# Will this change to a Trainium2 kernel pass its check?

The kernel runs 3 model parts in a row (loftr, citri, dsdec) on the 8 cores of one Trainium2 chip. It is written with Tile and Bass and kept as a source tree under src/, which a build step joins into one file. The check builds it, runs it in the instruction-level simulator with the race detector on, and compares the outputs with a reference. The source before the change passes.

## The change

~~~diff
--- a/src/citri/plan.py
+++ b/src/citri/plan.py
@@ -4,9 +4,9 @@
     "qpad whose "
 )
 PAIR = (
-    "ident gb2 h3p hidp psend wup wdown wgate wupg wuk wukT lat0 lat1 lat2 latT "
+    "ident gb2 h3p hidp psend wup wdown wgate wupg wuk wukT lat0 lat1 latT "
 )
 DOWN = (
-    "ones5 ident y0o vc2 hid2 precv wdown yT ysum ysb wsq lat3 lat4 lat5 latT "
+    "ones5 ident y0o vc2 hid2 precv wdown yT ysum ysb wsq lat2 lat3 lat4 latT "
 )
 
--- a/src/dsdec/plan.py
+++ b/src/dsdec/plan.py
@@ -1,6 +1,6 @@
 WQ, WUK, LAT, ROT, WGATE, WUV, WO, WUP, WDOWN = 9, 10, 11, 17, 18, 19, 23, 24, 25
 GATE = (
-    "ident ones5 eps e2r sq sqb vc2 gl wex yT y0o y1T y1r x3f x3 x3q xg vc3 r3 r3c ones10 wq3 wkv qn qr turn wukT rot rotT wgate "
+    "ident ones5 eps e2r sq sqb vc2 gl wex yT y0o y1T y1r x3f x3 x3q xg vc3 r3 r3c ones10 wq3 wkv qn qr turn wukT lat5 latT rot rotT wgate "
 )
 ATTEND = (
     "ones5 ident eps qall qpad kvall latn lsq gc krt turn latT rotT P smx PT whose pn PTn lat0 lat1 lat2 lat3 lat4 lat5 ctxT wuv0 wuv1 wuv2 "
--- a/src/schedule.py
+++ b/src/schedule.py
@@ -82,7 +82,7 @@
     with section(k, "pair", "01234567", plan2.PAIR):
         n = vectors.pads(k, n)
         n = cache.keys(k, n, 4)
-        n = cache.latents(k, n, 0, ((5, 6, 0), (7, 4, 0), (5, 6, 2)))
+        n = cache.latents(k, n, 0, ((5, 6, 0), (7, 4, 0)))
         n = up.run(k, n, False)
         n = down.partial(k, n)
         close(k, n, "pair")
@@ -95,7 +95,7 @@
     with section(k, "down", "01234567", plan2.DOWN, ("gate", 3, a.e2s[:])):
         n = down.own(k, n)
         n = gate.squeeze(k, n, k.mark.gate)
-        n = cache.latents(k, n, 3, ((3, 4, 0), (5, 6, 0), (1, 2, 0)))
+        n = cache.latents(k, n, 2, ((3, 4, 0), (5, 6, 0), (1, 2, 0)))
         consts.warm(k, 7, 16)
         close(k, n, "down")
     return n
@@ -114,6 +114,7 @@
         for sem, value in ((k.act, q.act), (k.dve, q.dve), (k.mark.qs, 2)):
             k.nc.tensor.wait_ge(sem, value)
         n = d = out2.rest(k, n)
+        n = cache.latents(k, n, 5, ((2, 5, 0),))
         n = cache.rotary(k, n, (7, 3, 4))
         n = out2.turn(k, n, o.pool, d.dve)
         close(k, n, "gate")
~~~

## Review

The change moves the latent chunk lat2 from pair to down, and lat5 from down to gate, where it runs after out2.rest. Where are latents, lat tiles and latT named across src?

~~~text
$ grep -rnE 'latents|latT|"lat|LAT|lat[0-9]' src
src/citri/plan.py:3:    "ones10 vc2 diag wup wdown wsq wex vr3 vc3 csb cs turn ub mu2 c2 c2q rs3 gb2 hid2 wq3 wkv wuk lat0 lat1 lat2 lat3 lat4 lat5 rot qs "
src/citri/plan.py:7:    "ident gb2 h3p hidp psend wup wdown wgate wupg wuk wukT lat0 lat1 lat2 latT "
src/citri/plan.py:10:    "ones5 ident y0o vc2 hid2 precv wdown yT ysum ysb wsq lat3 lat4 lat5 latT "
src/schedule.py:85:        n = cache.latents(k, n, 0, ((5, 6, 0), (7, 4, 0), (5, 6, 2)))
src/schedule.py:98:        n = cache.latents(k, n, 3, ((3, 4, 0), (5, 6, 0), (1, 2, 0)))
src/common/arena.py:36:    ("kvs", [48, 72], BF), ("kvall", [6, 8, 72], BF), ("latn", [6, 576], BF), ("lsq", [6, 4], F32), ("krt", [64, 6], BF),
src/common/arena.py:55:DIAGB = [("latT", [128, 6, 4, 513], BF)]
src/common/arena.py:56:OWN = [("wq3", [128, 16, 384], BF), ("wsq", [128, 8, 128], BF), ("wex", [128, 1024], BF), *((f"lat{b}", [128, 4, 512], BF) for b in range(6)), ("rot", [128, 6, 4, 64], BF),
src/common/arena.py:58:LATE = [("wdown3", [128, 24, 256], BF)]
src/common/arena.py:83:    put("late", g, LATE, 12288)
src/common/arena.py:92:        self.lat, self.wuv = [getattr(self, f"lat{b}") for b in range(6)], [getattr(self, f"wuv{b}") for b in range(4)]
src/dsdec/latent.py:22:    nc.vector.tensor_copy(a.latT[:, :, :, NEW], a.bf(0)[:, 0:24].rearrange("p (c b) -> p b c", c=4)).then_inc(k.dve, 1)
src/dsdec/plan.py:1:WQ, WUK, LAT, ROT, WGATE, WUV, WO, WUP, WDOWN = 9, 10, 11, 17, 18, 19, 23, 24, 25
src/dsdec/plan.py:6:    "ones5 ident eps qall qpad kvall latn lsq gc krt turn latT rotT P smx PT whose pn PTn lat0 lat1 lat2 lat3 lat4 lat5 ctxT wuv0 wuv1 wuv2 "
src/dsdec/cache.py:2:from src.dsdec.plan import LAT, ROT, WUK
src/dsdec/cache.py:11:def latents(k, n, first, banks):
src/dsdec/cache.py:19:                stream.wait(nc.tensor, k, LAT + b)
src/dsdec/cache.py:26:                copy(a.latT[:, b, 2 * h:2 * h + 2, at:at + 256], src[:, :, s * 256:s * 256 + 256]).then_inc(sem, 1)
src/dsdec/scores.py:16:            keys = a.latT[:, b, c, at:at + m] if c < 4 else a.rotT[:, b, at:at + m]
~~~

The grep placed latents in src/dsdec/cache.py at line 11, called at lines 85 and 98 of src/schedule.py, and latT in DIAGB of src/common/arena.py. Which banks, semaphores and queue waits does cache.py use for each chunk?

~~~text
$ cat -n src/dsdec/cache.py | sed -n '1,60p'
1	from src.common import stream
2	from src.dsdec.plan import LAT, ROT, WUK
3	from src.common import transposes
4	def keys(k, n, bank):
5	    nc, a = k.nc, k.a
6	    stream.wait(nc.tensor, k, WUK)
7	    transposes.turn(k, bank, ((a.wuk[:, c, h, :], h * 512 + c * 128) for h in range(2) for c in range(4))).then_inc(k.pe, 1)
8	    nc.vector.wait_ge(k.pe, n.pe + 1)
9	    nc.vector.tensor_copy(a.wukT[:].rearrange("p h c -> p (h c)"), a.bf(bank)).then_inc(k.dve, 1)
10	    return n._replace(pe=n.pe + 1, dve=n.dve + 1)
11	def latents(k, n, first, banks):
12	    nc, a = k.nc, k.a
13	    for i, (*pair, left) in enumerate(banks):
14	        b = first + i
15	        for h in range(2):
16	            bank = a.bf(pair[h])
17	            nc.tensor.wait_ge(*((k.dve, n.dve + left) if h else (k.act, n.act + left)))
18	            if h == 0:
19	                stream.wait(nc.tensor, k, LAT + b)
20	            cols = [slice(128 * (2 * h + c), 128 * (2 * h + c) + 128) for c in range(2)]
21	            transposes.turn(k, pair[h], ((a.lat[b][:, j, cols[c]], c * 512 + j * 128) for c in range(2) for j in range(4))).then_inc(k.pe, 1)
22	            engine, copy, sem = ((nc.scalar, nc.scalar.copy, k.act), (nc.vector, nc.vector.tensor_copy, k.dve))[h]
23	            engine.wait_ge(k.pe, n.pe + 2 * i + h + 1)
24	            src = bank.rearrange("p (c s) -> p c s", c=2)
25	            for s, at in ((0, 0), (1, 257)):
26	                copy(a.latT[:, b, 2 * h:2 * h + 2, at:at + 256], src[:, :, s * 256:s * 256 + 256]).then_inc(sem, 1)
27	    m = len(banks)
28	    return n._replace(pe=n.pe + 2 * m, act=n.act + 2 * m, dve=n.dve + 2 * m)
29	def rotary(k, n, banks):
30	    nc, a = k.nc, k.a
31	    stream.wait(nc.tensor, k, ROT)
32	    for i in range(3):
33	        bank = a.bf(banks[i])
34	        transposes.turn(k, banks[i], ((a.rot[:, 2 * i + b, j, :], b * 512 + j * 128) for b in range(2) for j in range(4))).then_inc(k.pe, 1)
35	        engine, copy, sem = ((nc.scalar, nc.scalar.copy, k.act) if i == 1 else (nc.vector, nc.vector.tensor_copy, k.dve))
36	        engine.wait_ge(k.pe, n.pe + i + 1)
37	        src = bank[0:64, :].rearrange("p (b s) -> p b s", b=2)
38	        for s, at in ((0, 0), (1, 257)):
39	            copy(a.rotT[:, 2 * i:2 * i + 2, at:at + 256], src[:, :, s * 256:s * 256 + 256]).then_inc(sem, 1)
40	    return n._replace(pe=n.pe + 3, act=n.act + 2, dve=n.dve + 4)
~~~

Lines 11 to 28 showed each chunk turned in two banks, the first bank copied by the scalar engine and the second by the vector engine, with PE waits on act and dve counts. What surrounds both moved chunks in src/schedule.py?

~~~text
$ cat -n src/schedule.py | sed -n '1,80p'
1	from src.citri import conv, down, gate, pair, up
2	from src.citri import load as load2
3	from src.citri import norm as norm2
4	from src.citri import out as out2
5	from src.citri import plan as plan2
6	from src.common import consts, rows, stream
7	from src.common.kernel import START
8	from src.common.sections import close, section, solo
9	from src.dsdec import cache, context, final, latent, scores, vectors, weights
10	from src.dsdec import down as down3
11	from src.dsdec import load as load3
12	from src.dsdec import mlp as mlp3
13	from src.dsdec import oproj as oproj3
14	from src.dsdec import plan as plan3
15	from src.dsdec import query as query3
16	from src.loftr import kv, load, mlp, norm, oproj, out, query, state
17	from src.loftr import plan as plan1
18	def first(k):
19	    with section(k, "state", "01234567", plan1.STATE, ("state", 4, k.a.ssend[:])):
20	        load.start(k)
21	        n = consts.fixed(k, START)
22	        k.nc.tensor.wait_ge(k.dve, 1)
23	        consts.warm(k, 3, 60)
24	        n = h = norm.first(k, n)
25	        n = p = kv.project(k, n, 0, h)
26	        n = h = norm.second(k, n)
27	        n = kv.counts(k, n)
28	        n = kv.activate(k, n, 0, p.pe)
29	        n = p = kv.project(k, n, 1, h)
30	        n = kv.activate(k, n, 1, p.pe)
31	        n = kv.state(k, n, k.mark.state)
32	        n = query.project(k, n)
33	        n = load2.taps(k, n)
34	        n = load2.columns(k, n)
35	        n = load.columns(k, n)
36	        n = consts.means(k, n)
37	        n = state.blank(k, n)
38	        consts.warm(k, 3, 24)
39	        close(k, n, "state")
40	    return n
41	def second(k, n):
42	    a = k.a
43	    with section(k, "dense", "01234567", plan1.DENSE + plan2.DENSE,
44	                 ("h3", 1, a.h3[:]), ("y0r", 1, a.y0r[:])):
45	        stream.behind(k, 1)
46	        n = vectors.columns(k, n)
47	        n = mlp.bias(k, n)
48	        n = norm2.bias(k, n)
49	        n = conv.diagonals(k, n, range(8))
50	        n = state.total(k, n)
51	        n = query.mix(k, n)
52	        n = o = oproj.run(k, n)
53	        n = mlp.norm(k, n)
54	        n = mlp.up(k, n)
55	        n = vectors.turn(k, n)
56	        n = mlp.down(k, n)
57	        stream.run(k, plan1.WMUP, load.weights(k, "w_mup", "w_mdown"))
58	        stream.run(k, plan2.WUP, load2.second(k, o.pe))
59	        n = conv.edges(k, n)
60	        load3.latent(k)
61	        n = c = conv.run(k, n)
62	        n = r = out.turn(k, n)
63	        n = vectors.blank(k, n)
64	        n = norm2.run(k, n, c.pe)
65	        k.nc.vector.wait_ge(k.dve, n.dve)
66	        k.nc.vector.nop().then_inc(k.mark.h3, 1)
67	        n = up.run(k, n, True)
68	        n = out.copy(k, n, r.pe)
69	        k.nc.vector.wait_ge(k.dve, n.dve)
70	        k.nc.vector.nop().then_inc(k.mark.y0r, 1)
71	        stream.run(k, plan3.WQ, load3.second(k))
72	        close(k, n, "dense")
73	    k.tc.no_sync_barrier()
74	    return n
75	def half(k, n):
76	    a = k.a
77	    pair.norm(k)
78	    with solo(k, "rows0", k.y0[:, :], a.y0r[:]):
79	        rows.send(k, out.places(k, k.y0), k.far.y0, k.sent.y0)
80	        k.nc.gpsimd.nop().then_inc(k.mark.rows0, 1)
~~~

Lines 1 to 80 stop before the latents calls, which the first grep printed at lines 85 and 98. What do the pair, down and gate sections of src/schedule.py hold, and in which order do out2.rest, cache.rotary and out2.turn run?

~~~text
$ cat -n src/schedule.py | sed -n '80,159p'
80	        k.nc.gpsimd.nop().then_inc(k.mark.rows0, 1)
81	    k.tc.no_sync_barrier()
82	    with section(k, "pair", "01234567", plan2.PAIR):
83	        n = vectors.pads(k, n)
84	        n = cache.keys(k, n, 4)
85	        n = cache.latents(k, n, 0, ((5, 6, 0), (7, 4, 0), (5, 6, 2)))
86	        n = up.run(k, n, False)
87	        n = down.partial(k, n)
88	        close(k, n, "pair")
89	    k.tc.no_sync_barrier()
90	    pair.parts(k, n)
91	    with solo(k, "y0", k.y0[:, :], k.a.y0r[:]):
92	        rows.keep(k, out.places(k, k.y0), k.own.y0)
93	        rows.landed(k, k.y0, k.far.y0, 3, (k.own.y0, 48), k.mark.y0)
94	    rows.store(k, k.y0, k.outs[0])
95	    with section(k, "down", "01234567", plan2.DOWN, ("gate", 3, a.e2s[:])):
96	        n = down.own(k, n)
97	        n = gate.squeeze(k, n, k.mark.gate)
98	        n = cache.latents(k, n, 3, ((3, 4, 0), (5, 6, 0), (1, 2, 0)))
99	        consts.warm(k, 7, 16)
100	        close(k, n, "down")
101	    return n
102	def third(k, n):
103	    a = k.a
104	    with section(k, "gate", "01234567", plan3.GATE, ("kvs", 1, a.kvs[:]), ("qs", 2, a.qs[:])):
105	        stream.behind(k, 2)
106	        stream.run(k, plan3.WGATE, load3.third(k))
107	        n = gate.excite(k, n)
108	        n = o = out2.own(k, n)
109	        consts.warm(k, 0, 22)
110	        n = gate.forward(k, n)
111	        n = query3.norm(k, n)
112	        n = q = query3.project(k, n, k.mark.kvs)
113	        n = query3.absorb(k, n, k.mark.qs)
114	        for sem, value in ((k.act, q.act), (k.dve, q.dve), (k.mark.qs, 2)):
115	            k.nc.tensor.wait_ge(sem, value)
116	        n = d = out2.rest(k, n)
117	        n = cache.rotary(k, n, (7, 3, 4))
118	        n = out2.turn(k, n, o.pool, d.dve)
119	        close(k, n, "gate")
120	    return n
121	def fourth(k, n):
122	    with section(k, "attend", "01234567", plan3.ATTEND, ("mixs", 1, k.a.mixs[:])):
123	        stream.behind(k, 3)
124	        stream.run(k, plan3.WUV, load3.fourth(k))
125	        n = p = scores.pack(k, n)
126	        n = final.blank(k, n)
127	        k.nc.tensor.wait_ge(k.act, p.act)
128	        k.nc.tensor.wait_ge(k.dve, p.dve)
129	        n = a = scores.scores(k, n, 0, 1)
130	        n = b = scores.scores(k, n, 1, 1)
131	        n = latent.run(k, n)
132	        k.nc.tensor.wait_ge(k.dve, n.dve)
133	        n = c = scores.scores(k, n, 0, 0)
134	        n = d = scores.scores(k, n, 1, 0)
135	        shifted = []
136	        for t, counts in enumerate(((a.pe, c.pe), (b.pe, d.pe))):
137	            n = weights.shift(k, n, t, counts)
138	            shifted.append(n.dve)
139	        scaled = []
140	        for t in range(2):
141	            n = w = weights.powers(k, n, t, shifted[t])
142	            n = weights.divide(k, n, t, w.act)
143	            n = weights.new(k, n, t)
144	            scaled.append(n.dve)
145	        for t in range(2):
146	            n = weights.turn(k, n, t, scaled[t])
147	        n = context.context(k, n)
148	        n = context.mix(k, n, k.mark.mixs)
149	        consts.warm(k, 3, 24)
150	        close(k, n, "attend")
151	    return n
152	def run(k):
153	    n = first(k)
154	    state.gather(k)
155	    stream.release(k)
156	    n = second(k, n)
157	    n = half(k, n)
158	    gate.gather(k)
159	    stream.release(k)
~~~

The schedule lines showed stream.behind, stream.run and stream.release around the sections. What does src/common/stream.py do in these functions and in wait?

~~~text
$ grep -rnE '.*' src/common/stream.py
1:from src.common.kernel import RING
2:def run(k, first, loads):
3:    sp = k.nc.sync
4:    for i, (out, src, credits) in enumerate(loads, first):
5:        if i >= RING:
6:            sp.wait_ge(k.ring[i % RING], 16 * (i // RING))
7:        for sem, value in credits:
8:            sp.wait_ge(sem, value)
9:        sp.dma_start(out=out, in_=src).then_inc(k.ring[i % RING], 16)
10:def landed(k, i):
11:    return k.ring[i % RING], 16 * (i // RING + 1)
12:def wait(engine, k, i):
13:    engine.wait_ge(*landed(k, i))
14:def release(k):
15:    k.tc.no_sync_barrier()
16:    k.nc.gpsimd.nop().then_inc(k.go, 1)
17:    k.tc.no_sync_barrier()
18:def behind(k, i):
19:    k.nc.sync.wait_ge(k.go, i)
~~~

The stream lines import RING from src/common/kernel.py without its value. What do kernel.py lines set for RING, START, the semaphores and the marks?

~~~text
$ grep -rnE '.*' src/common/kernel.py
1:from collections import namedtuple
2:from types import SimpleNamespace
3:from src.common.arena import Arena
4:from src.common.ops import BF
5:Counts = namedtuple("Counts", "pe act dve pool")
6:START = Counts(0, 0, 0, 0)
7:RING = 8
8:SMALL = "gains taps citri dsdec edge x0 x1 loftr keys values issued latent"
9:SECTIONS = "state dense pair down gate attend project mlp final"
10:MARKS = "state gate kvs qs mixs os hid3 pair y0 rows0 y0r h3 parts rows1 y1 out0 out1 out2 out3"
11:ROWS = "y0 y1 fs"
12:class Kernel:
13:    def __init__(self, tc, ins, outs):
14:        def sems(kind, names, **options):
15:            return SimpleNamespace(**{n: tc.alloc_semaphore(f"{kind}_{n}", **options) for n in names.split()})
16:        self.tc, self.nc, self.ins, self.outs = tc, tc.nc, ins, outs
17:        self.a = Arena(tc.nc)
18:        self.pe, self.act, self.dve, self.pool = (tc.alloc_semaphore(f"at_{n}") for n in Counts._fields)
19:        self.ring = [tc.alloc_semaphore(f"ring{i}") for i in range(RING)]
20:        self.go = tc.alloc_semaphore("go")
21:        self.small, self.fin, self.mark = sems("small", SMALL), sems("fin", SECTIONS), sems("mark", MARKS)
22:        self.far, self.sent, self.own = sems("far", ROWS, fresh=True), sems("sent", ROWS + " pair"), sems("own", "y0 y1")
23:        self.pair = sems("pair", "credit h3 parts", fresh=True)
24:        self.y0 = tc.nc.dram_tensor("y0_every", [1280, 512], BF)
25:        self.y1 = tc.nc.dram_tensor("y1_every", [1024, 1024], BF)
~~~

Schedule lines 113 to 118 showed out2.rest before rotary and out2.turn. Which banks, counts and engines does src/citri/out.py use in own, rest and turn?

~~~text
$ grep -rnE '.*' src/citri/out.py
1:from src.common.ops import OP
2:def own(k, n):
3:    pool, a = k.nc.gpsimd, k.a
4:    pool.wait_ge(k.dve, n.dve)
5:    for b in range(4):
6:        pool.tensor_scalar(a.y1T[:, b, :], a.yT[:, b, :], a.gl[:, 2, b:b + 1], None, OP.mult).then_inc(k.pool, 1)
7:    pool.wait_ge(k.pool, n.pool + 4)
8:    pool.tensor_tensor(a.y1T[:, 0:4, :], a.y1T[:, 0:4, :], a.y0o[:, :, 0:128], OP.add).then_inc(k.pool, 1)
9:    return n._replace(pool=n.pool + 5)
10:def rest(k, n):
11:    a = k.a
12:    for b in range(4, 8):
13:        k.nc.vector.scalar_tensor_tensor(a.y1T[:, b, :], a.yT[:, b, :], a.gl[:, 2, b:b + 1], a.y0o[:, b % 4, 0:128], OP.mult, OP.add).then_inc(k.dve, 1)
14:    return n._replace(dve=n.dve + 4)
15:def turn(k, n, pool, dve):
16:    nc, a = k.nc, k.a
17:    for b in range(8):
18:        nc.tensor.wait_ge(*((k.pool, pool) if b < 4 else (k.dve, dve - 7 + b)))
19:        ins = nc.tensor.transpose(a.bf(1)[:, b * 128:b * 128 + 128], a.y1T[:, b, :], a.ident[:])
20:    ins.then_inc(k.pe, 1)
21:    nc.scalar.wait_ge(k.pe, n.pe + 1)
22:    nc.scalar.copy(a.y1r[:], a.bf(1)).then_inc(k.act, 1)
23:    return n._replace(pe=n.pe + 1, act=n.act + 1)
24:def places(k, every):
25:    return [[(every[96 + 116 * r:212 + 116 * r, :], k.a.y1r[0:116, :]), (every[12 * r:12 * r + 12, :], k.a.y1r[116:128, :])] for r in range(8)]
~~~

RING is 8 and out.py counts four vector steps in rest. Open hazards: banks 4 and 7 entering up.run, banks 2 and 5 in gate, ring slots. What does src/citri/up.py wait for per bank?

~~~text
$ grep -rnE '.*' src/citri/up.py
1:from src.citri.config import VEC
2:from src.citri.pair import HALF
3:from src.citri.plan import WUP
4:from src.common import stream
5:from src.common.gemm import block, product
6:from src.common.ops import AF, OP
7:def run(k, n, own):
8:    nc, a = k.nc, k.a
9:    x, hid, width = (a.h3, a.hid2, 129) if own else (a.h3p, a.hidp, 128)
10:    if not own:
11:        nc.tensor.wait_ge(k.pair.h3, HALF)
12:    for o in range(8):
13:        out = a.f32(o % 4)
14:        if o >= 4 or not own:
15:            nc.tensor.wait_ge(k.act, n.act + o - 3)
16:        ready = [[(k.dve, n.dve - 7 + i), stream.landed(k, WUP + i // 4)] if own and o == 0 else [] for i in range(8)]
17:        product(k, out[:, 0:width], ((block(a.wup, i, o), x[:, i, 0:width], *ready[i]) for i in range(8))).then_inc(k.pe, 1)
18:        if own:
19:            at = VEC["b_up"] + o
20:            nc.vector.wait_ge(k.pe, n.pe + o + 1)
21:            nc.vector.tensor_tensor(a.gb2[:, o:o + 1], out[:, 128:129], a.vc2[:, at:at + 1], OP.add).then_inc(k.dve, 1)
22:            nc.scalar.wait_ge(k.dve, n.dve + o + 1)
23:        nc.scalar.wait_ge(k.pe, n.pe + o + 1)
24:        nc.scalar.activation(out=hid[:, o, :], in_=out[:, 0:128], func=AF.Gelu_apprx_tanh, bias=a.gb2[:, o:o + 1]).then_inc(k.act, 1)
25:    return n._replace(pe=n.pe + 8, act=n.act + 8, dve=n.dve + (8 if own else 0))
~~~

Line 86 and 87 of the schedule follow the latents call in pair with up.run and down.partial. Which banks and counts does src/citri/down.py use in partial and own?

~~~text
$ grep -rnE '.*' src/citri/down.py
1:from src.citri.config import VEC
2:from src.citri.pair import HALF
3:from src.citri.plan import WDOWN
4:from src.common import stream
5:from src.common.gemm import block, product
6:from src.common.ops import OP
7:def partial(k, n):
8:    nc, a = k.nc, k.a
9:    nc.tensor.wait_ge(k.dve, n.dve)
10:    stream.wait(nc.tensor, k, WDOWN)
11:    for o in range(8):
12:        out = a.f32(4 + o % 4)[:, 0:128]
13:        if o >= 4:
14:            nc.tensor.wait_ge(k.act, n.act + o - 3)
15:        product(k, out, ((block(a.wdown, i, o), a.hidp[:, i, :], *[(k.act, n.act - 7 + i)] * (o == 0)) for i in range(8))).then_inc(k.pe, 1)
16:        nc.scalar.wait_ge(k.pe, n.pe + o + 1)
17:        nc.scalar.copy(a.psend[:, o, :], out).then_inc(k.act, 1)
18:    return n._replace(pe=n.pe + 8, act=n.act + 8)
19:def own(k, n):
20:    nc, a = k.nc, k.a
21:    for o in range(8):
22:        out = a.f32(o)[:, 0:128]
23:        product(k, out, ((block(a.wdown, i, o), a.hid2[:, i, :]) for i in range(8))).then_inc(k.pe, 1)
24:    nc.vector.wait_ge(k.pair.parts, HALF)
25:    for o in range(8):
26:        nc.vector.wait_ge(k.pe, n.pe + o + 1)
27:        bias = a.vc2[:, VEC["b_down"] + o:VEC["b_down"] + o + 1]
28:        nc.vector.scalar_tensor_tensor(a.yT[:, o, :], a.f32(o)[:, 0:128], bias, a.precv[:, o, :], OP.add, OP.add, accum_out=a.ysum[:, o:o + 1]).then_inc(k.dve, 1)
29:    return n._replace(pe=n.pe + 8, dve=n.dve + 8)
~~~

Schedule lines 111 to 115 place the query calls ahead of the moved chunk. Which banks does src/dsdec/query.py write and read, and which counts does it raise in norm, project and absorb?

~~~text
$ grep -rnE '.*' src/dsdec/query.py
1:from src.common import exchange, stream
2:from src.common.ops import AF, OP, spread
3:from src.dsdec.config import VEC
4:from src.dsdec.plan import WQ
5:from src.common.gemm import product
6:def norm(k, n):
7:    nc, a = k.nc, k.a
8:    nc.scalar.wait_ge(k.dve, n.dve)
9:    nc.scalar.activation(out=a.x3q[:], in_=a.x3[:], func=AF.Square).then_inc(k.act, 1)
10:    nc.vector.wait_ge(k.dve, n.dve)
11:    for i in range(2):
12:        g = a.vc3[:, VEC["g_a"] + 8 * i:VEC["g_a"] + 8 * i + 8]
13:        nc.vector.tensor_tensor(a.xg[:, 8 * i:8 * i + 8, :], a.x3[:], spread(g, 2, 48), OP.mult).then_inc(k.dve, 1)
14:    nc.tensor.wait_ge(k.act, n.act + 1)
15:    product(k, a.f32(2)[:, 0:48], ((a.ones10[:], a.x3q[:, b, :]) for b in range(8))).then_inc(k.pe, 1)
16:    product(k, a.f32(3)[0:48, 0:1], ((a.x3q[:, b, :], a.ones10[:, 0:1]) for b in range(8))).then_inc(k.pe, 1)
17:    for i, (out, src, m) in enumerate(((a.r3[:], a.f32(2)[:, 0:48], 128), (a.r3c[:], a.f32(3)[0:48, 0:1], 48))):
18:        nc.scalar.wait_ge(k.pe, n.pe + i + 1)
19:        nc.scalar.activation(out=out, in_=src, func=AF.Ln, bias=a.eps[:m, 1:2]).then_inc(k.act, 1)
20:        nc.scalar.wait_ge(k.act, n.act + 2 * i + 2)
21:        nc.scalar.activation(out=out, in_=out, func=AF.Exp, scale=-0.5).then_inc(k.act, 1)
22:    return n._replace(pe=n.pe + 2, act=n.act + 5, dve=n.dve + 2)
23:def project(k, n, mark):
24:    nc, a = k.nc, k.a
25:    q, r, kv = a.f32(4)[:, 0:96], a.f32(5)[0:64, 0:96], a.f32(6)[0:48, 0:72]
26:    stream.wait(nc.tensor, k, WQ)
27:    for out, at, m in ((q, 0, 128), (r, 128, 64)):
28:        for h in range(2):
29:            ins = product(k, out[:, h * 48:h * 48 + 48], ((a.wq3[:, i, h * 192 + at:h * 192 + at + m], a.xg[:, i, :], *[(k.dve, n.dve - 1 + i // 8)] * (i % 8 == 0)) for i in range(16)))
30:        ins.then_inc(k.pe, 1)
31:    nc.tensor.wait_ge(k.small.latent, 16)
32:    product(k, kv, ((a.xg[:, i, :], a.wkv[:, i, :]) for i in range(16))).then_inc(k.pe, 1)
33:    nc.vector.wait_ge(k.act, n.act - 2)
34:    for i, (out, src, m) in enumerate(((a.qn, q, 128), (a.qr, r, 64))):
35:        nc.vector.wait_ge(k.pe, n.pe + i + 1)
36:        nc.vector.tensor_tensor(out[:], src.rearrange("p (h t) -> p h t", h=2), spread(a.r3[0:m, :], 1, 2), OP.mult).then_inc(k.dve, 1)
37:    nc.scalar.wait_ge(k.act, n.act)
38:    nc.scalar.wait_ge(k.pe, n.pe + 3)
39:    nc.scalar.activation(out=a.kvs[:], in_=kv, func=AF.Copy, scale=a.r3c[:, 0:1]).then_inc(mark, 1)
40:    return n._replace(pe=n.pe + 3, dve=n.dve + 2)
(59 lines in all)
~~~

Schedule lines 97, 107 and 110 call gate.squeeze, excite and forward. Which banks, counts and engines does src/citri/gate.py use there?

~~~text
$ grep -rnE '.*' src/citri/gate.py
1:from src.citri.config import NEXT, VEC
2:from src.citri.plan import WEX, WSQ
3:from src.common import exchange, stream
4:from src.common.ops import AF, AX, OP, spread
5:from src.common.gemm import product
6:def squeeze(k, n, mark):
7:    nc, a = k.nc, k.a
8:    nc.gpsimd.wait_ge(k.pool, n.pool)
9:    nc.gpsimd.tensor_copy(a.e2s[:, 48:72].rearrange("p (b c) -> p b c", b=4), a.y0o[:, :, NEXT]).then_inc(mark, 1)
10:    nc.gpsimd.wait_ge(k.dve, n.dve)
11:    nc.gpsimd.tensor_copy(a.e2s[:, 0:48].rearrange("p (b c) -> p b c", b=8), a.yT[:, :, NEXT]).then_inc(mark, 1)
12:    nc.vector.wait_ge(k.dve, n.dve)
13:    nc.vector.tensor_copy(a.ysb[:], a.ysum[:]).then_inc(k.dve, 1)
14:    stream.wait(nc.tensor, k, WSQ)
15:    nc.tensor.wait_ge(k.dve, n.dve + 1)
16:    out = a.f32(0)[:, 0:1]
17:    product(k, out, ((a.wsq[:, i, :], a.ysb[:, i:i + 1]) for i in range(8))).then_inc(k.pe, 1)
18:    nc.vector.wait_ge(k.pe, n.pe + 1)
19:    nc.vector.tensor_copy(a.e2s[:, 72:73], out).then_inc(mark, 1)
20:    return n._replace(pe=n.pe + 1, dve=n.dve + 1)
21:def gather(k):
22:    exchange.broadcast(k.tc, (k.a.e2r[:], k.a.e2s[:], exchange.GATHER))
23:def excite(k, n):
24:    nc, a = k.nc, k.a
25:    nc.vector.tensor_reduce(a.sq[:, 0:1], a.e2r[:, :, 72], AX.X, OP.add).then_inc(k.dve, 1)
26:    nc.scalar.wait_ge(k.dve, n.dve + 1)
27:    nc.scalar.activation(out=a.sqb[:], in_=a.sq[:, 0:1], func=AF.Relu, scale=1 / 1024, bias=a.vc2[:, VEC["b_sq"]:VEC["b_sq"] + 1]).then_inc(k.act, 1)
28:    stream.wait(nc.tensor, k, WEX)
29:    nc.tensor.wait_ge(k.act, n.act + 1)
30:    for o in range(8):
31:        ins = nc.tensor.matmul(a.f32(1)[:, o:o + 1], a.wex[:, o * 128:o * 128 + 128], a.sqb[:], start=True, stop=True)
32:    ins.then_inc(k.pe, 1)
33:    nc.vector.wait_ge(k.pe, n.pe + 1)
34:    nc.vector.tensor_tensor(a.gl[:, 1, :], a.f32(1)[:, 0:8], a.vc2[:, VEC["b_ex"]:VEC["b_ex"] + 8], OP.add).then_inc(k.dve, 1)
35:    nc.scalar.wait_ge(k.dve, n.dve + 2)
36:    nc.scalar.activation(out=a.gl[:, 1, :], in_=a.gl[:, 1, :], func=AF.Tanh, scale=0.5).then_inc(k.act, 1)
37:    nc.scalar.preload_act_table_set("natural_log_exp_and_others")
38:    nc.vector.wait_ge(k.act, n.act + 2)
39:    nc.vector.scalar_tensor_tensor(a.gl[:, 2, :], a.gl[:, 1, :], 1.0, a.gl[:, 0, :], OP.add, OP.mult).then_inc(k.dve, 1)
40:    return n._replace(pe=n.pe + 1, act=n.act + 2, dve=n.dve + 3)
(52 lines in all)
~~~

Up.py, down.py and gate.py show pair banks 4 to 7 covered by down.py lines 9 and 15 (dve full count, act n.act-7), and query.py lines 17 and 36 reading banks 2 and 5. What banks and counts does absorb use?

~~~text
$ cat -n src/dsdec/query.py | sed -n '40,59p'
40	    return n._replace(pe=n.pe + 3, dve=n.dve + 2)
41	def absorb(k, n, mark):
42	    nc, a = k.nc, k.a
43	    nc.tensor.wait_ge(k.dve, n.dve - 1)
44	    for c in range(4):
45	        for h in range(2):
46	            at = (2 * c + h) * 48
47	            ins = nc.tensor.matmul(a.f32(7)[:, at:at + 48], a.wukT[:, h, c * 128:c * 128 + 128], a.qn[:, h, :], start=True, stop=True)
48	    ins.then_inc(k.pe, 1)
49	    nc.tensor.wait_ge(k.dve, n.dve)
50	    nc.tensor.matmul(a.f32(0)[0:64, 0:96], a.turn[:], a.qr[:].rearrange("p h t -> p (h t)"), start=True, stop=True).then_inc(k.pe, 1)
51	    nc.scalar.wait_ge(k.pe, n.pe + 1)
52	    qs = a.qs[:].rearrange("p s i b -> p i s b")
53	    nc.scalar.copy(qs[:, 0:8], a.f32(7)[:, 0:384].rearrange("p (i s b) -> p i s b", i=8, s=8)).then_inc(mark, 1)
54	    nc.vector.wait_ge(k.pe, n.pe + 2)
55	    nc.vector.tensor_copy(qs[0:64, 8:10], a.f32(0)[0:64, 0:96].rearrange("p (i s b) -> p i s b", i=2, s=8)).then_inc(mark, 1)
56	    return n._replace(pe=n.pe + 2)
57	def scatter(k):
58	    exchange.broadcast(k.tc, (k.a.kvall[:], k.a.kvs[:], dict(rearrange="R (S b) c -> S b R c")),
59	                       (k.a.qall[:].rearrange("p r i b -> p r (i b)"), k.a.qs[:].rearrange("p s i b -> p (s i b)"), dict(rearrange="R p (S f) -> S p R f")))
~~~

The hazards of banks 4 and 7 and of banks 2 and 5 have been followed through these lines, with dense's own list left unread beyond its lat names. Does the check on the changed kernel agree with passes?

## Verdict

1. The change moves lat2's transposes from pair to down and lat5's from down to gate, after out2.rest, in banks 2 and 5.
2. Pair: chunk 1 uses banks 7 and 4; bank 4 waits for the keys copy through n.dve. up.run uses banks 0 to 3. down.partial waits for n.dve (line 9) and act n.act-7 (line 15), the first gelu, which follows the chunk copies on the scalar engine. Banks 4 to 7 are free.
3. Down: gate.py line 15 makes PE wait for the vector reads of all eight product banks; banks 3 to 6, 1 and 2 then differ.
4. Gate: bank 2's reader (query.py lines 17-19) is covered by q.act, bank 5's (line 36) by q.dve, at schedule.py lines 114-115. Absorb's banks 7 and 0 are covered by qs 2. Rotary keeps banks 7, 3, 4; turn keeps bank 1 and d.dve. The weightiest risk, banks 2 and 5, is closed.
5. Ring: lat5 is load 16, slot 0, value 48. Load 24 shares the slot, but stream.py line 6 holds it until 48. lat2, load 13, needs 32 on slot 5; load 21 waits for 32. No foreign increment meets either wait. Loads precede release 2, so no cycle.

Forecast: passes.

## The check

~~~text
tile_stack_loftr_citri_dsdec.py: 49 modules, 1560 lines
Relative error of output 0 in the simulator: 2.718e-03
Relative error of output 1 in the simulator: 3.253e-03
Relative error of output 2 in the simulator: 4.538e-03
1 passed
~~~

## What the pass rests on

The check answered passes, with all three outputs close to the reference. rotary in cache.py lines 29 to 40 has no PE wait on act or dve, so nothing in it orders PE after chunk 5's copies if they read bank 7, 3 or 4. Does the race detector report the overlap when chunk 5's second bank is 3 in place of 5?

The bank pair (2, 5) for chunk 5 guards the copies into latT. rotary runs next on banks 7, 3 and 4, and cache.py line 34 transposes there after a ring wait alone, with no PE wait for the chunk's copies. With bank 3 as second bank, the earlier reader of bank 3 stays covered by q.act, but nothing orders PE's rotary transposes into bank 3 after the vector copies of lines 23 to 26, which then read it. The race detector should report PE's write of bank3 against the vector read.

~~~diff
--- a/src/schedule.py
+++ b/src/schedule.py
@@ -114,7 +114,7 @@
         for sem, value in ((k.act, q.act), (k.dve, q.dve), (k.mark.qs, 2)):
             k.nc.tensor.wait_ge(sem, value)
         n = d = out2.rest(k, n)
-        n = cache.latents(k, n, 5, ((2, 5, 0),))
+        n = cache.latents(k, n, 5, ((2, 3, 0),))
         n = cache.rotary(k, n, (7, 3, 4))
         n = out2.turn(k, n, o.pool, d.dve)
         close(k, n, "gate")
~~~

Data race: the build succeeds and the simulator stops with RaceCondition on bank3, between a vector copy of latT's chunk 5 (cache.py line 26) and a PE transpose of rotary (transposes.py line 4).

~~~text
tile_stack_loftr_citri_dsdec.py: 49 modules, 1560 lines
E   concourse.bass_interp.WorkerRaceCondition: Worker process crashed during simulation: 1 (exit code 1), 2 (exit code 1), 3 (exit code 1), 4 (exit code 1), 5 (exit code 1), 6 (exit code 1), 7 (exit code 1), 8 (exit code 1)
E   Worker 1 raised bass_rust.PsumBankConflict: PSUM bank conflict (core 0): PE WRITE(bank3) and the earlier DVE READ(bank3) both use PSUM bank 3, partitions 0-31, and nothing orders them: the earlier instruction is DVE instruction #127 and engine PE is only synchronized with DVE instructions through #126. Two engines may not access one 2048-byte PSUM bank within the same 32-partition quadrant at the same time, reads included and whether or not their bytes overlap (here partitions 0-127 on DVE and 0-63 on PE): the bank is one single-ported RAM per partition and the hardware does not arbitrate. On trn2 the NEFF runs to completion and NRT reports TRAINIUM_NC_ERROR_TYPE_PSUM_COLLISION (NRT_EXEC_COMPLETED_WITH_ERR, code 1004), a colliding read can return corrupted data and a colliding Activation or DVE write is mostly dropped; measured for every pairing of a PE write, an Activation read or write and a DVE read or write in one block, clean across quadrants and across banks. Order the two with a semaphore wait, or put them on different banks. (neuron-cc's scheduler fences such pairs, in a 
E   Prior Instruction I-3646 : DVE TensorCopy wait:S[at_pe]>=95 out=[dt.bfloat16@timed_kernel/latT_223_set+11286:[[12312, 128], [513, 2], [1, 256]]] in=[dt.bfloat16@bank3_set:[[1024, 128], [512, 2], [1, 256]]]  update:S[at_dve]++1 layer=timed_kernel
E   Current Instruction I-3660 :  PE Matmult out=[dt.bfloat16@bank3_set:[[1024, 64], [1, 128]]] in=[dt.bfloat16@timed_kernel/ident_94_set:[[128, 128], [1, 128]], dt.bfloat16@timed_kernel/rot_233_set+512:[[1536, 128], [1, 64]]] start_tensor_calc=True stop_tensor_calc=True is_transpose=True tile_size=(128, 64) tile_position=(0, 0)  layer=timed_kernel
E   Prior READ AP: PhysicalAccessPattern(ap=[[1024, 128], [512, 2], [1, 256]], offset=0, dtype=dt.bfloat16, dynamic_ap_info=None, memref='bank3', memsetref='bank3_set', shape_register=None, bass_ap=None)
E   Current WRITE AP: PhysicalAccessPattern(ap=[[1024, 64], [1, 128]], offset=0, dtype=dt.bfloat16, dynamic_ap_info=None, memref='bank3', memsetref='bank3_set', shape_register=None, bass_ap=None)
E   Prior Instruction Traceback:
E     File "test_sim_stack_loftr_citri_dsdec.py", line 1161, in test_tile_stack_loftr_citri_dsdec
E       _rtest()
E     File "test_sim_stack_loftr_citri_dsdec.py", line 867, in test_tile_stack_loftr_citri_dsdec
E       _ret = tile_stack_loftr_citri_dsdec_kernel(tc, ins, outs)
E     File "src/main.py:9, in tile_stack_loftr_citri_dsdec_kernel
E       schedule__run(common_kernel__Kernel(tc, ins, outs))
E     File "src/schedule.py:161, in schedule__run
E       n = schedule__third(k, n)
E     File "src/schedule.py:117, in schedule__third
E       n = dsdec_cache__latents(k, n, 5, ((2, 3, 0),))
E     File "src/dsdec/cache.py:26, in dsdec_cache__latents
E       copy(a.latT[:, b, 2 * h:2 * h + 2, at:at + 256], src[:, :, s * 256:s * 256 + 256]).then_inc(sem, 1)
E   Current Instruction Traceback:
E     File "test_sim_stack_loftr_citri_dsdec.py", line 1161, in test_tile_stack_loftr_citri_dsdec
E       _rtest()
E     File "test_sim_stack_loftr_citri_dsdec.py", line 867, in test_tile_stack_loftr_citri_dsdec
E       _ret = tile_stack_loftr_citri_dsdec_kernel(tc, ins, outs)
E     File "src/main.py:9, in tile_stack_loftr_citri_dsdec_kernel
E       schedule__run(common_kernel__Kernel(tc, ins, outs))
E     File "src/schedule.py:161, in schedule__run
E       n = schedule__third(k, n)
E     File "src/schedule.py:118, in schedule__third
E       n = dsdec_cache__rotary(k, n, (7, 3, 4))
E     File "src/dsdec/cache.py:34, in dsdec_cache__rotary
E       common_transposes__turn(k, banks[i], ((a.rot[:, 2 * i + b, j, :], b * 512 + j * 128) for b in range(2) for j in range(4))).then_inc(k.pe, 1)
E     File "src/common/transposes.py:4, in common_transposes__turn
E       ins = k.nc.tensor.transpose(k.a.bf(bank)[0:m, at:at + n], src, k.a.ident[0:n, 0:n])
E   (The other workers' errors are in this exception's `raised`, and on stderr.)
1 failed
~~~

## Why

In gate, chunk 5 is turned in banks 2 and 5. PE waits for their earlier readers in query.py through q.act and q.dve, at schedule.py lines 114-115 and again by count at cache.py line 17. rotary then writes banks 7, 3 and 4 with no PE wait for chunk 5's copies into latT; the passing version has no bank in common. With bank 3 in place of 5, worker 1 raised PsumBankConflict: rotary's PE write of bank3 against the vector copy, DVE instruction #127, with PE synchronized only through #126. The runs do not isolate the reader waits, the ring waits or lat2's move. In these runs rotary held where no chunk copy unawaited by PE read a bank it wrote, and failed where one did.

Read before the verdict: src/dsdec/cache.py:1-60, src/schedule.py:1-80, src/schedule.py:80-159, src/dsdec/query.py:40-59.
